# Will this change to a Trainium2 kernel pass its check?

The kernel runs 3 model parts in a row (vith, stable3, phimoe) on the 8 cores of one Trainium2 chip. It is written with Tile and Bass and kept as a source tree under src/, which a build step joins into one file. The check builds it, runs it in the instruction-level simulator with the race detector on, and compares the outputs with a reference. The source before the change passes.

## The change

~~~diff
--- a/src/common/sections.py
+++ b/src/common/sections.py
@@ -11,10 +11,10 @@
     ).split(),
     "second": (
         "eye low lowT sel eps st mv rcp y0 row3 rows4 w3 hn w_o3 cs sn P3a0 P3a1 P3b0 P3b1 part3 y1 qkT3 qk3 v3 mix3 inbox3 "
-        "mT3 rot turn h hall res slot places backs "
+        "mT3 rot turn h hall res "
     ).split(),
     "third": (
-        "eye sel colf y0 slot pick w_gate0 w_gate1 w_gate1b w_upm inbox3 w_dn_b w_dn_a0 w_dn_a1 hall y1b hid_rows sg hid4 hxT yx backs "
+        "eye sel colf y0 slot places pick w_gate0 w_gate1 w_gate1b w_upm inbox3 w_dn_b w_dn_a0 w_dn_a1 hall y1b hid_rows sg hid4 hxT yx backs "
         "res inbox4 y2 "
     ).split(),
 }
--- a/src/phimoe/order.py
+++ b/src/phimoe/order.py
@@ -1,5 +1,5 @@
 from src.common import warm
-from src.phimoe import experts, finish, load
+from src.phimoe import experts, finish, load, route
 from src.stable3 import finish as stable3_finish
 def first_pass(k, a, d, y1b):
     load.late(k)
@@ -11,13 +11,14 @@
     stable3_finish.send_tile(k, 0, y1b, a)
     d = experts.units(k, d)
     a, d = experts.down(k, a, d, lambda *x: finish.send_experts(k, *x))
+    d = route.backs(k, d)
     a = stable3_finish.fold_tile(k, 1, a)
     stable3_finish.send_tile(k, 1, y1b, a)
     return a, d
 def some(k):
     return k.t.w_upm[:, 0].rearrange("p b n -> p (b n)")[:, :512]
 def output(k, a, d, y2):
-    warm.keep_d(k, d, some(k), 8)
+    warm.keep_d(k, d, some(k), 6)
     for h in range(2):
         for i in range(2):
             d = finish.combine(k, h, i, d)
--- a/src/stable3/order.py
+++ b/src/stable3/order.py
@@ -4,7 +4,6 @@
 from src.phimoe import finish as phimoe_finish
 from src.phimoe import load as phimoe_load
 from src.phimoe import norm as phimoe_norm
-from src.phimoe import route
 from src.stable3 import attend, finish, out_proj, qkv
 from src.vith import finish as vith_finish
 from src.vith import order as vith_order
@@ -26,6 +25,8 @@
     u = t + 1
     def also(place, a, d):
         return extra[place](a, d) if place in extra else (a, d)
+    def idle(d):
+        warm.keep_d(k, d, k.t.w3[:, 9].rearrange("p s c -> p (s c)")[:, :512], 1)
     a = rows = qkv.project(k, "qk", t, a)
     qkv.rotate(k, t, rows)
     d = qkv.project(k, "v", t, d, by=k.dve)
@@ -46,11 +47,14 @@
         phimoe_norm.give_credit(k, a)
         k.w3_read = a
     a, d = also("v_u", a, d)
+    idle(d)
     a = weighed = weights(k, t, a, lifted)
+    idle(d)
     a = cols = qkv.columns(k, u, a)
     a, d = also("weights", a, d)
     d = mixed = attend.values(k, t, d, weighed)
     a, d = also("values", a, d)
+    idle(d)
     d = attend.row_max(k, u, 0, d, cols)
     a = flipped = out_proj.flip_mix(k, t, a, mixed)
     d = scored = attend.row_max(k, u, 1, d, cols)
@@ -66,6 +70,7 @@
     a, d = chunk(k, t, 3, a, d, flipped, 0)
     a = flipped = out_proj.flip_mix(k, u, a, mixed)
     a, d = also("last", a, d)
+    idle(d)
     for c in range(4):
         a, d = chunk(k, u, c, a, d, flipped, c % 2)
         if t == 0 and c == 0:
@@ -105,11 +110,9 @@
     def rows_out(a, d):
         finish.send_rows(k, y1)
         return a, d
-    def backs(a, d):
-        return a, route.backs(k, d)
     def norm(a, d):
         phimoe_norm.root(k, 9, rows[0])
         phimoe_norm.send(k, 9)
         return a, d
-    return pair(k, 2, a, d, v=fold_low, qk=fold_high, v_u=rows_out, weights=norm, last=backs)
+    return pair(k, 2, a, d, v=fold_low, qk=fold_high, v_u=rows_out, weights=norm)
 
~~~

## Review

The change moves the backs step from src/stable3/order.py to src/phimoe/order.py, moves the places tile from the second to the third section list, and drops slot and backs from the second list. Which lines in src/phimoe read or write the tiles backs, places, slot and pick?

~~~text
$ grep -rnE 'backs|places|t\.slot|T\.slot|pick|\bres\b' src/phimoe
src/phimoe/experts.py:12:            yield slot[:, 0, j * 128 : j * 128 + 128], T.hall[:, i, 4 * q + j :: 16], T.pick[:, i, :], i == 0, i == 1
src/phimoe/experts.py:110:        out, gate = k.t.yx[:, c * 512 : c * 512 + 512], k.t.slot[:, 1:]
src/phimoe/route.py:14:def places(k, d):
src/phimoe/route.py:33:    dve.tensor_scalar(T.slot[:, :1], ps[:, 128:129], 1.0, None, OP.add)
src/phimoe/route.py:48:            dve.tensor_scalar(T.pick[:, i, cols], row, T.route[:, c], T.chosen[:, c], OP.is_equal, OP.mult)
src/phimoe/route.py:49:            op = dve.tensor_scalar(T.pick_g[:, i, cols], row, T.route[:, c], T.gates_f[:, c], OP.is_equal, OP.mult)
src/phimoe/route.py:51:def flip_places(k, d):
src/phimoe/route.py:59:        op = pe.matmul(gates, T.pick_g[:, i, :], T.one_all[:, :1], start=i == 0, stop=i == 1)
src/phimoe/route.py:62:    dve.tensor_copy(T.slot[:, 1:], gates)
src/phimoe/route.py:63:    dve.tensor_copy(T.places[:], out).then_inc(s.d_free, 1)
src/phimoe/route.py:65:def backs(k, d):
src/phimoe/route.py:75:                op = pe.matmul(out, rows, T.places[:].rearrange("p i t -> p (i t)"), start=True, stop=True)
src/phimoe/route.py:78:        found = T.backs[:, r : r + 4].rearrange("p (b u) t -> p b (u t)", b=2)
src/phimoe/route.py:79:        dve.tensor_scalar(found, slot[:], T.slot[:, :1], None, OP.is_equal).then_inc(s.d_free, 1)
src/phimoe/route.py:87:        op = k.pe.transpose(out[:, i, :], k.t.pick_g[:, i, :], k.t.eye[:])
src/phimoe/plan.py:13:    "pick": (12224, (128, 2, 128), BF, 4, 8),
src/phimoe/plan.py:14:    "pick_g": (12736, (128, 2, 128), BF, 4, 8),
src/phimoe/plan.py:17:    "places": (14144, (16, 2, 128), BF, 4, 9),
src/phimoe/plan.py:32:    "backs": (50944, (128, 8, 256), BF, 7, 9),
src/phimoe/plan.py:34:    "res": (177152, (128, 2, 256), BF, 7, 9),
src/phimoe/finish.py:6:        dst, src = k.t.res[:, :, h * 128 : h * 128 + 128], k.t.y1[ROWS, h * 1024 : h * 1024 + 1024]
src/phimoe/finish.py:21:        op = pe.matmul(out, T.backs[:, r, i * 128 : i * 128 + 128], T.inbox4[:, h, r], start=r == 0, stop=r == 7)
src/phimoe/finish.py:24:    dve.tensor_tensor(T.y2[:, h, i], out, T.res[:, i, h * 128 : h * 128 + 128], OP.add).then_inc(s.d_free, 1)
~~~

The search showed tile entries in src/phimoe/plan.py, with byte offsets plus two further numbers such as 4, 9 for places and 7, 9 for backs. What are the offsets and lifetimes of all tiles in that plan?

~~~text
$ cat -n src/phimoe/plan.py | sed -n '1,60p'
1	from concourse import mybir
2	from src.common.types import BF, F32
3	from src.phimoe.config import PIECES
4	TENSORS = {
5	    "gates": (8352, (128, 2, 2), BF, 0, 8),
6	    "gates_all": (8896, (128, 2, 16), BF, 0, 8),
7	    "chosen_all": (8960, (128, 2, 16), BF, 4, 8),
8	    "gates_f": (11808, (128, 4), F32, 4, 8),
9	    "chosen": (11840, (128, 4), F32, 4, 8),
10	    "chosen_b": (11872, (128, 4), BF, 4, 8),
11	    "count": (11904, (128, 1), mybir.dt.int32, 4, 8),
12	    "route": (11936, (128, 72), F32, 4, 8),
13	    "pick": (12224, (128, 2, 128), BF, 4, 8),
14	    "pick_g": (12736, (128, 2, 128), BF, 4, 8),
15	    "place_b": (13248, (128, 2, 16), BF, 4, 8),
16	    "slot": (13312, (128, 2), F32, 4, 9),
17	    "places": (14144, (16, 2, 128), BF, 4, 9),
18	    "w_gate0": (75776, (128, 16, 448), BF, 3, 8),
19	    "w_gate1": (90112, (128, 12, 448), BF, 3, 8),
20	    "w_gate1b": (100864, (128, 4, 448), BF, 4, 8),
21	    "w_upm": (104448, (128, 2, 16, 448), BF, 4, 8),
22	    "w_dn_b": (62720, (128, 3, 2048), BF, 7, 8),
23	    "w_dn_a0": (190336, (128, 2, 2048), BF, 7, 8),
24	    "w_dn_a1": (39936, (128, 2, 2048), BF, 8, 8),
25	    "h": (58624, (64, 2048), BF, 7, 7),
26	    "hall": (31744, (128, 2, 2048), BF, 8, 8),
27	    "hid_rows": (4768, (128, 512), BF, 8, 8),
28	    "sg": (48128, (128, 448), F32, 8, 8),
29	    "hid4": (29696, (128, 4, 128), BF, 8, 8),
30	    "hxT": (25600, (128, 16, 128), BF, 8, 8),
31	    "yx": (16384, (128, 2048), BF, 8, 9),
32	    "backs": (50944, (128, 8, 256), BF, 7, 9),
33	    "inbox4": (200576, (128, 2, 8, 128), BF, 8, 9),
34	    "res": (177152, (128, 2, 256), BF, 7, 9),
35	    "y2": (199552, (128, 2, 2, 128), BF, 8, 9),
36	    "part4": (133120, (128, 2, 2048), BF, 8, 9),
37	    "yx2": (141312, (128, 2048), BF, 8, 9),
38	    "extra": (145408, (128, 2048), BF, 8, 9),
39	    "back2": (149504, (128, 256), BF, 8, 9),
40	}
41	EARLY = ["g_p", "b_p", "gates", "gates_all"]
42	FIRST = [f"gate0{i}" for i in range(PIECES)] + [f"gate1{i}" for i in range(PIECES - 2)]
43	MIDDLE = [f"gate1{i}" for i in range(PIECES - 2, PIECES)] + [f"up{x}{i}" for i in range(PIECES // 2 - 1) for x in range(2)]
44	MIDDLE_B = [f"up{x}{i}" for i in range(PIECES // 2 - 1, PIECES) for x in range(2)]
45	LATE_A0 = ["dn00", "dn01"]
46	LATE_B = [f"dn1{j}" for j in range(3)]
47	LATE_A1 = ["dn020", "dn021", "dn03", "dn13"]
~~~

The search in src/phimoe also showed that backs, from src/phimoe/route.py line 65, reads places and slot and writes backs (lines 75 to 79). What does backs wait for, and what counts does it raise?

~~~text
$ cat -n src/phimoe/route.py | sed -n '1,80p'
1	from src.common.stream import N
2	from src.common.types import AX, BF, OP
3	from src.phimoe.config import SLOTS
4	def choose(k, after_d):
5	    s, T, dve = k.s, k.t, k.dve
6	    for n in (N["gates"], N["gates_all"]):
7	        dve.wait_ge(s.ld[n % 16], 16 * (n // 16 + 1))
8	    dve.wait_ge(s.d_free, after_d)
9	    dve.tensor_scalar(T.chosen_all[:], T.gates_all[:], 0.0, None, OP.not_equal)
10	    dve.tensor_copy(T.gates_f[:], T.gates[:].rearrange("p i x -> p (i x)")).then_inc(s.gate, 1)
11	    dve.wait_ge(s.gate, 1)
12	    dve.tensor_scalar(T.chosen[:], T.gates_f[:], 0.0, None, OP.not_equal)
13	    dve.tensor_scalar(T.chosen_b[:], T.gates_f[:], 0.0, None, OP.not_equal).then_inc(s.gate, 1)
14	def places(k, d):
15	    s, T, pe, dve = k.s, k.t, k.pe, k.dve
16	    ps = k.pd[d % 2][:, 0]
17	    pe.wait_ge(s.gate, 2)
18	    pe.wait_ge(s.d_free, max(d - 1, 0))
19	    first, second = T.chosen_b[:, :2], T.chosen_b[:, 2:]
20	    pe.matmul(ps[:, 0:2], T.upper[:], first, start=True, stop=True)
21	    pe.matmul(ps[:, 2:4], T.upper[:], second, start=True, stop=False)
22	    pe.matmul(ps[:, 2:4], T.one_all[:], first, start=False, stop=True)
23	    for i in range(2):
24	        pe.matmul(ps[:, 72:88], T.one_all[:], T.chosen_all[:, i], start=i == 0, stop=i == 1)
25	    pe.matmul(ps[:, 8:72], T.one_all[:], T.upper[:, :64], start=True, stop=True)
26	    pe.matmul(ps[:, 96:112], T.upper[:], T.chosen_all[:, 0], start=True, stop=True)
27	    pe.matmul(ps[:, 112:128], T.upper[:], T.chosen_all[:, 1], start=True, stop=False)
28	    pe.matmul(ps[:, 112:128], T.one_all[:], T.chosen_all[:, 0], start=False, stop=True)
29	    for x in range(2):
30	        op = pe.matmul(ps[64 * x : 64 * x + 64, 128:129], T.upper[:, :SLOTS], T.one_all[:, :1], start=True, stop=True)
31	    op.then_inc(s.d_full, 1)
32	    dve.wait_ge(s.d_full, d + 1)
33	    dve.tensor_scalar(T.slot[:, :1], ps[:, 128:129], 1.0, None, OP.add)
34	    dve.scalar_tensor_tensor(T.place_b[:], ps[:, 96:128].rearrange("p (i x) -> p i x", i=2), 1.0, T.chosen_all[:], OP.add, OP.mult)
35	    dve.tensor_copy(T.route[:, :4], ps[:, :4])
36	    dve.tensor_reduce(T.count[:], ps[:, 72:88], AX.X, OP.max).then_inc(s.gate, 1)
37	    dve.tensor_copy(T.route[:, 8:], ps[:, 8:72]).then_inc(s.d_free, 1)
38	    dve.wait_ge(s.d_free, d + 1)
39	    seat(k).then_inc(s.gate, 1)
40	    return d + 1
41	def seat(k):
42	    T, dve = k.t, k.dve
43	    row = T.route[:, 8:]
44	    for i in range(2):
45	        for x in range(2):
46	            c = slice(2 * i + x, 2 * i + x + 1)
47	            cols = slice(x * SLOTS, x * SLOTS + SLOTS)
48	            dve.tensor_scalar(T.pick[:, i, cols], row, T.route[:, c], T.chosen[:, c], OP.is_equal, OP.mult)
49	            op = dve.tensor_scalar(T.pick_g[:, i, cols], row, T.route[:, c], T.gates_f[:, c], OP.is_equal, OP.mult)
50	    return op
51	def flip_places(k, d):
52	    s, T, pe, dve = k.s, k.t, k.pe, k.dve
53	    out, gates = flipped(k.pd[d % 2])[:16].rearrange("p (i t) -> p i t", i=2), k.pd[d % 2][:, 1, :1]
54	    pe.wait_ge(s.gate, 4)
55	    pe.wait_ge(s.d_free, max(d - 1, 0))
56	    for i in range(2):
57	        pe.transpose(out[:, i, :], T.place_b[:, i, :], T.eye[:])
58	    for i in range(2):
59	        op = pe.matmul(gates, T.pick_g[:, i, :], T.one_all[:, :1], start=i == 0, stop=i == 1)
60	    op.then_inc(s.d_full, 1)
61	    dve.wait_ge(s.d_full, d + 1)
62	    dve.tensor_copy(T.slot[:, 1:], gates)
63	    dve.tensor_copy(T.places[:], out).then_inc(s.d_free, 1)
64	    return d + 1
65	def backs(k, d):
66	    s, T, pe, dve = k.s, k.t, k.pe, k.dve
67	    for r in range(0, 8, 4):
68	        slot = k.pd[d % 2]
69	        pe.wait_ge(s.d_free, max(d - 1, 0))
70	        for u in range(4):
71	            for x in range(2):
72	                expert = 2 * (r + u) + x
73	                rows = T.eye[:16, expert : expert + 1].to_broadcast([16, SLOTS])
74	                out = slot[64 * x : 64 * x + 64, u // 2, u % 2 * 256 : u % 2 * 256 + 256]
75	                op = pe.matmul(out, rows, T.places[:].rearrange("p i t -> p (i t)"), start=True, stop=True)
76	        op.then_inc(s.d_full, 1)
77	        dve.wait_ge(s.d_full, d + 1)
78	        found = T.backs[:, r : r + 4].rearrange("p (b u) t -> p b (u t)", b=2)
79	        dve.tensor_scalar(found, slot[:], T.slot[:, :1], None, OP.is_equal).then_inc(s.d_free, 1)
80	        d += 1
~~~

Plan.py lists the offsets; route.backs waits on d_free and d_full and raises both twice. The change adds idle, which calls warm.keep_d on w3 column 9, at four places of pair in src/stable3/order.py. Which PSUM slot does warm.keep_d write, and behind which wait?

~~~text
$ cat -n src/common/warm.py | sed -n '1,40p'
1	def start(k, count):
2	    k.pe.wait_ge(k.s.cst, 2)
3	    k.pe.wait_ge(k.s.cst_d, 1)
4	    for _ in range(count):
5	        k.pe.matmul(k.pd[1][:, 0, :128], k.t.eye[:], k.t.eye[:], start=True, stop=True)
6	def keep_d(k, d, data, count):
7	    k.pe.wait_ge(k.s.d_free, max(d - 1, 0))
8	    for _ in range(count):
9	        k.pe.matmul(k.pd[d % 2][:, 0, :], k.t.eye[:], data, start=True, stop=True)
10	def table(k, fn):
11	    k.act.wait_ge(k.s.cst_d, 1)
12	    k.act.activation(k.t.mv[:, 0, 7:8], k.t.eps[:, 0:1], fn)
~~~

The added idle reads w3 on the tensor engine after the line of src/stable3/order.py where w3_read is fixed. Who uses w3_read, and which lines place, load or read w3?

~~~text
$ grep -rnE 'w3_read|\bw3\b|"w3"' src
src/stable3/order.py:47:        k.w3_read = a
src/stable3/plan.py:9:    "w3": (31744, (128, 10, 3, 320), BF, 2, 7),
src/stable3/weights.py:16:    dve.scalar_tensor_tensor(T.w3[:, j], T.raw3[:, :, 1, j, :], col(k, "g_s", 10 + j), tmp, OP.mult, OP.add).then_inc(s.cb_d, 1)
src/stable3/qkv.py:37:            pe.matmul(slot[:, u, :320], tokens, T.w3[:, j, x], start=j == 0, stop=False)
src/common/sections.py:5:        "bcol rows4 angles raw3 w3 tmp3 alln hn w_o3 gates gates_f chosen chosen_b count route pick pick_g place_b slot places gates_all "
src/common/sections.py:9:        "eye low lowT sel eps st mv rcp x1 inbox y0 n1 nT row3 rows4 w3 alln hn w_o3 w_upm cs sn P3a0 P3a1 P3b0 P3b1 part3 "
src/common/sections.py:13:        "eye low lowT sel eps st mv rcp y0 row3 rows4 w3 hn w_o3 cs sn P3a0 P3a1 P3b0 P3b1 part3 y1 qkT3 qk3 v3 mix3 inbox3 "
src/phimoe/load.py:46:    k.sp.wait_ge(k.s.a_full, k.w3_read)
~~~

After the change backs is written in first_pass, before combine in output. What does combine wait for before it reads T.backs on the tensor engine?

~~~text
$ cat -n src/phimoe/finish.py | sed -n '1,60p'
1	from src.common.exchange import GAIN, push, to_first
2	from src.common.types import OP
3	from src.phimoe.config import ROWS
4	def send_input(k):
5	    for h in range(2):
6	        dst, src = k.t.res[:, :, h * 128 : h * 128 + 128], k.t.y1[ROWS, h * 1024 : h * 1024 + 1024]
7	        push(k, dst, src, k.s.r_res, k.s.t_y, rearrange="R (i p) (S n) -> S (R p) i n", sizes={"i": 2, "S": 8})
8	def send_experts(k, h, after_a, after_d):
9	    k.pool.wait_ge(k.s.a_free, after_a)
10	    k.pool.wait_ge(k.s.d_free, after_d)
11	    src = k.t.yx[:, h * 1024 : h * 1024 + 1024]
12	    push(k, k.t.inbox4[:, h], src, (k.s.r_m, k.s.r_m2)[h], k.s.t_m, rearrange="R p (S n) -> S p R n", sizes={"S": 8})
13	def combine(k, h, i, d):
14	    s, T, pe, dve = k.s, k.t, k.pe, k.dve
15	    out = k.pd[d % 2][:, 0, :128]
16	    if i == 0:
17	        pe.wait_ge((s.r_m, s.r_m2)[h], GAIN)
18	        dve.wait_ge(s.r_res, 2 * GAIN)
19	    pe.wait_ge(s.d_free, max(d - 1, 0))
20	    for r in range(8):
21	        op = pe.matmul(out, T.backs[:, r, i * 128 : i * 128 + 128], T.inbox4[:, h, r], start=r == 0, stop=r == 7)
22	    op.then_inc(s.d_full, 1)
23	    dve.wait_ge(s.d_full, d + 1)
24	    dve.tensor_tensor(T.y2[:, h, i], out, T.res[:, i, h * 128 : h * 128 + 128], OP.add).then_inc(s.d_free, 1)
25	    return d + 1
26	def send_output(k, h, after_d, y2):
27	    k.pool.wait_ge(k.s.d_free, after_d)
28	    dst = y2[h][:, :].rearrange("(i p) (r n) -> r p i n", i=2, r=8)
29	    for rank, send in to_first(k):
30	        send(dst[rank], k.t.y2[:, h], (k.s.r_y20, k.s.r_y21)[h], k.s.t_y, own=False)
~~~

The w3_read search pointed to src/phimoe/load.py line 46, where sp waits on a_full. Which tile does that load overwrite, and does it land on the bytes of w3 column 9?

~~~text
$ cat -n src/phimoe/load.py | sed -n '1,70p'
1	import concourse.bass as bass
2	from src.common.exchange import GAIN, SENT
3	from src.common.stream import load
4	from src.phimoe import experts
5	from src.phimoe.config import PIECES
6	from src.phimoe.plan import FIRST, MIDDLE, MIDDLE_B
7	from src.vith.load import column
8	def early(k):
9	    column(k, "g_p", k.ins["phimoe_g_m"])
10	    column(k, "b_p", k.ins["phimoe_b_m"])
11	    gates = k.ins["phimoe_gates"].rearrange("(i p) x -> p i x", p=128)
12	    load(k, "gates", k.t.gates[:], gates[:, :, bass.ds(k.pid * 2, 2)])
13	    load(k, "gates_all", k.t.gates_all[:], gates)
14	def piece(k, n, x, i, window):
15	    T, m = k.t, 16 // PIECES
16	    w = k.ins[f"phimoe_w_{n}"][x].rearrange("(p j) n -> p j n", p=128)[:, m * i : m * i + m]
17	    load(k, f"{n}{x}{i}", experts.block(k, n, x, slice(m * i, m * i + m)), w, window=window)
18	def first(k, after_d):
19	    k.sp.wait_ge(k.s.d_full, after_d)
20	    k.sp.wait_ge(k.s.r_h22, GAIN)
21	    for name in FIRST:
22	        piece(k, "gate", int(name[4]), int(name[5]), 4)
23	def middle(k, after_a):
24	    k.sp.wait_ge(k.s.a_free, after_a)
25	    k.sp.wait_ge(k.s.cb_d, 10)
26	    k.sp.wait_ge(k.s.r_in0, 2 * GAIN)
27	    for name in MIDDLE:
28	        piece(k, name[:-2], int(name[-2]), int(name[-1]), 5)
29	def middle_b(k):
30	    k.sp.wait_ge(k.s.r_n1, GAIN)
31	    for name in MIDDLE_B:
32	        piece(k, "up", int(name[2]), int(name[3]), 5)
33	def late_a0(k):
34	    k.sp.wait_ge(k.s.hn, 4)
35	    for j in range(2):
36	        load(k, f"dn0{j}", k.t.w_dn_a0[:, j], k.ins["phimoe_w_down"][0, j * 128 : j * 128 + 128, :], window=4)
37	def late_b(k, after_d):
38	    t, w = k.t, k.ins["phimoe_w_down"]
39	    for sem in (k.s.t_p1, k.s.t_p2, k.s.t_q1):
40	        k.sp.wait_ge(sem, 2 * SENT)
41	    k.sp.wait_ge(k.s.d_full, after_d)
42	    for j in range(3):
43	        load(k, f"dn1{j}", t.w_dn_b[:, j], w[1, j * 128 : j * 128 + 128, :], window=4)
44	def late(k):
45	    t, w = k.t, k.ins["phimoe_w_down"]
46	    k.sp.wait_ge(k.s.a_full, k.w3_read)
47	    k.sp.wait_ge(k.s.r_h, GAIN)
48	    for h in range(2):
49	        cols = slice(h * 1024, h * 1024 + 1024)
50	        load(k, f"dn02{h}", t.w_dn_a1[:, 0, cols], w[0, 256:384, cols], window=8)
51	    for x in range(2):
52	        load(k, f"dn{x}3", t.w_dn_a1[64 * x : 64 * x + 64, 1], w[x, 384:, :], window=8)
~~~

src/phimoe/order.py runs experts.units and experts.down right before the new place of backs, and line 110 of src/phimoe/experts.py is known to use T.slot as the gate of yx. How does down count its uses of the d ring?

~~~text
$ cat -n src/phimoe/experts.py | sed -n '81,140p'
81	        pe.wait_ge(free, n)
82	        op = multiply(k, unit_pieces(k, slot, "gate", range(4 * q, 4 * q + 4)))
83	    op.then_inc(s.a_full, 1)
84	    act.wait_ge(s.a_full, a + 1)
85	    act.activation(T.sg[:], slot[:, 0, :UNITS], FN.Silu).then_inc(s.a_free, 1)
86	    return a + 1
87	def hidden(k, d, after_a):
88	    s, T, pe, dve = k.s, k.t, k.pe, k.dve
89	    pe.wait_ge(s.d_free, max(d - 1, 0))
90	    multiply(k, unit_pieces(k, k.pd[d % 2], "up")).then_inc(s.d_full, 1)
91	    dve.wait_ge(s.a_free, after_a)
92	    dve.wait_ge(s.d_full, d + 1)
93	    dve.tensor_tensor(T.hid_rows[:, :UNITS], T.sg[:], k.pd[d % 2][:, 0, :UNITS], OP.mult).then_inc(s.d_free, 1)
94	    return d + 1
95	def units(k, d):
96	    s = k.s
97	    k.pe.wait_ge(s.d_free, d)
98	    flip_units(k, k.pd[d % 2]).then_inc(s.d_full, 1)
99	    k.dve.wait_ge(s.d_full, d + 1)
100	    flipped_units(k, k.dve.tensor_copy, k.pd[d % 2]).then_inc(s.d_free, 1)
101	    return d + 1
102	def down(k, a, d, send):
103	    landed(k, k.pe, "dn13")
104	    k.pe.wait_ge(k.s.d_free, d)
105	    for c in range(4):
106	        eng, free, full, n, slot = ring(k, c + 1, a, d)
107	        k.pe.wait_ge(free, max(n - 1, 0))
108	        multiply(k, down_pieces(k, slot, c)).then_inc(full, 1)
109	        eng.wait_ge(full, n + 1)
110	        out, gate = k.t.yx[:, c * 512 : c * 512 + 512], k.t.slot[:, 1:]
111	        if eng is k.act:
112	            op = eng.activation(out, slot[:, 0, :], FN.Copy, scale=gate)
113	        else:
114	            op = eng.tensor_scalar(out, slot[:, 0, :], gate, None, OP.mult)
115	        op.then_inc(free, 1)
116	        a, d = a + c % 2, d + (c % 2 == 0)
117	        if c % 2:
118	            send(c // 2, a, d)
119	    return a, d
~~~

Experts.py answers: down counts two d uses and backs two more, while combine in finish.py line 19 waits only for d minus 1. That leaves the write of backs for r from 4 possibly uncovered. Does fold_tile, which stands between them, wait on the vector engine?

~~~text
$ cat -n src/stable3/finish.py | sed -n '1,60p'
1	from src.common.exchange import GAIN, credit, to_first
2	from src.common.fold import chunk, sums
3	from src.stable3.out_proj import arrived
4	def fold_rows(k, h, n):
5	    s, T, pe, rows = k.s, k.t, k.pe, slice(32, 64)
6	    eng, copy, free, full, ring = ((k.dve, k.dve.tensor_copy, s.d_free, s.d_full, k.pd), (k.act, k.act.copy, s.a_free, s.a_full, k.pa))[h]
7	    slot = ring[n % 2]
8	    for i in range(2):
9	        pe.wait_ge(arrived(k, i)[h], GAIN)
10	    pe.wait_ge(free, max(n - 1, 0))
11	    sums(k, slot, T.inbox3, 1280 * h, 320, last=False)
12	    for c in range(4):
13	        op = pe.matmul(slot[chunk(c), 0, :320], T.eye[:96, rows], T.y0[:, 320 * c : 320 * c + 320], start=False, stop=True)
14	    op.then_inc(full, 1)
15	    eng.wait_ge(full, n + 1)
16	    for c in range(4):
17	        lo = 1280 * h + 320 * c
18	        op = copy(T.y1[rows, lo : lo + 320], slot[chunk(c), 0, :320])
19	    op.then_inc(free, 1)
20	    return n + 1
21	def fold_tile(k, i, a):
22	    s, T, pe, act, slot = k.s, k.t, k.pe, k.act, k.pa[a % 2]
23	    pe.wait_ge(s.a_free, max(a - 1, 0))
24	    for h in range(2):
25	        pe.wait_ge(arrived(k, i)[h], 2 * GAIN)
26	        for c in range(4):
27	            out, lo = slot[chunk(c), h, :320], 320 * c
28	            pe.matmul(out, T.sel[:, i, :], T.inbox3[:, i, 1280 * h + lo : 1280 * h + lo + 320], start=True, stop=False)
29	            op = pe.matmul(out, T.eye[:96, 64:96], T.y0[:, lo : lo + 320], start=False, stop=True)
30	    op.then_inc(s.a_full, 1)
31	    act.wait_ge(s.a_full, a + 1)
32	    act.copy(T.y1b[:, i], slot[:, :, :320]).then_inc(s.a_free, 1)
33	    return a + 1
34	def give_credit(k, after_a, after_d):
35	    k.pool.wait_ge(k.s.a_free, after_a)
36	    k.pool.wait_ge(k.s.d_free, after_d)
37	    credit(k, k.s.cr2)
38	def send_rows(k, y1):
39	    dst = y1[:, :].rearrange("(i r p) n -> r i p n", i=2, r=8)
40	    for rank, send in to_first(k):
41	        send(dst[rank], k.t.y1[32:64, :], k.s.r_y10, k.s.t_y)
42	def send_tile(k, i, y1, after_a):
43	    k.pool.wait_ge(k.s.a_free, after_a)
44	    dst = y1[i][:, :].rearrange("(r p) (h c n) -> r c p h n", r=8, h=2, c=4)
45	    for rank, send in to_first(k):
46	        for c in range(4):
47	            lo = 32 * c + 16 * i
48	            send(dst[rank, c], k.t.y1b[lo : lo + 16, i], (k.s.r_y11, k.s.r_y12)[i], k.s.t_y, quarter=c)
~~~

Fold_tile waits on a_free, arrivals and a_full, not on DVE. Finish.py line 12 shows the inbox4 exchange raising r_m, on which combine waits. Does push in src/common/exchange.py, the file named by the imports, tie r_m to anything that follows backs on the same core?

~~~text
$ cat -n src/common/exchange.py | sed -n '1,60p'
1	from concourse.replica_groups import get_cc_xor_peer_info
2	from src.common.types import ALL
3	GAIN = 16
4	SENT = 16
5	TO_FIRST = 96
6	def hello(k):
7	    k.pool.remote_sem_update_broadcast(k.s.hello, k.s.t_cr, bir_kernel_barrier=ALL)
8	def push(k, dst, src, recv, sent, **pattern):
9	    k.pool.remote_dma_broadcast_einops(dst, src, recv, sent, **pattern)
10	def scatter_tile(k, inbox, part, recv, sent):
11	    push(k, inbox, part, recv, sent, rearrange="R (S p) n -> S (R p) n")
12	def credit(k, sem):
13	    k.pool.remote_sem_update_broadcast(sem, k.s.t_cr)
14	def to_first(k):
15	    for arm in k.pool.switch_core_id():
16	        rank = arm.logical % 8
17	        peer = get_cc_xor_peer_info(arm.logical, rank, node_id_4=arm.node_id_4)
18	        def send(dst, src, recv, sent, own=True, quarter=None):
19	            mask = peer.peer_dma_mask
20	            engines = mask.bit_count() if rank or own else 0
21	            if quarter is not None:
22	                bits = [e for e in range(16) if mask >> e & 1][quarter * engines // 4 : (quarter + 1) * engines // 4]
23	                mask = sum(1 << e for e in bits)
24	            if engines:
25	                k.pool.remote_dma(dst, src, recv, sent, peer.peer_pid, peer.peer_routing_id, mask)
26	            if quarter in (None, 3):
27	                if engines < SENT:
28	                    k.pool.sem_inc(sent, SENT - engines)
29	                if rank or not own:
30	                    k.pool.sem_inc(recv, TO_FIRST if rank else SENT)
31	        yield rank, send
~~~

Push broadcasts the source it is given, here yx, and send_experts issues it before backs, so r_m is not tied to backs. Does the check report the vector write of T.backs against the read in combine?

## Verdict

1. The change moves route.backs from pair(2) to first_pass, after experts.down, and adds idle matmuls on w3 column 9.
2. Idle and w3: column 9 is 31744+9*1920=49024, and 512 BF16 values end at 50048. w_dn_a1 ends at 39936+8192=48128, so the load after w3_read misses it. sg (48128 to 49920) overlaps, but act writes it behind a later a_full (experts.py 83-85).
3. Places and slot: lives 4 to 9 in plan.py; places is now listed in the third section. The Tile boundary code was not read.
4. Backs, the heaviest risk: with entry count D, the vector write of r 4 to 7 raises d_free to D+2. Before, experts.units on the tensor engine waited d_free >= d (line 97), long before combine. Now keep_d and combine(0,0) start at d=D+2 and wait only for D+1 (warm.py 7, finish.py 19), which covers r 0 to 3. fold_tile waits a_free, arrivals and a_full; r_m comes from yx sends, whose d_free wait precedes backs. Line 21 reads r 4 to 7 unordered.
5. The detector's clock rule was not read, but it likely counts only waits: data race.

Forecast: data race.

## The check

~~~text
tile_stack_vith_stable3_phimoe.py: 45 modules, 1943 lines
E   concourse.bass_interp.WorkerRaceCondition: Worker process crashed during simulation: 2 (exit code 1), 6 (exit code 1), 7 (exit code 1), 8 (exit code 1)
E   Worker 2 raised bass_rust.RaceCondition: Single-core race (core 1)
E   READ(timed_kernel/backs_200) without proper synchronization with prior op WRITE(timed_kernel/backs_200) which is DVE instruction #252, but this READ is only synchronized with DVE instructions through #251.
E   Prior Instruction I-13088 : DVE TensorScalarPtr wait:S[d_full]>=76 out=[dt.bfloat16@timed_kernel/backs_200_set+1024:[[2048, 128], [1, 1024]]] in=[dt.float32@pd1_set:[[1024, 128], [1, 1024]], dt.float32@timed_kernel/slot_184_set:[[2, 128], [1, 1]]] op0=AluOpType.is_equal reverse0=False op1=AluOpType.bypass reverse1=False apply_transpose=False is_tensor_scalar_addr=False is_scalar_tensor_tensor=False is_tensor_tensor_scan=False negate_second_output=False  update:S[d_free]++1 layer=timed_kernel
E   Current Instruction I-16391 :  PE Matmult out=[dt.float32@pd0_set:[[1024, 128], [1, 128]]] in=[dt.bfloat16@timed_kernel/inbox4_201_set+512:[[2048, 128], [1, 128]], dt.bfloat16@timed_kernel/backs_200_set+1024:[[2048, 128], [1, 128]]] start_tensor_calc=False stop_tensor_calc=False tile_size=(128, 128) tile_position=(0, 0)  layer=timed_kernel
E   Prior WRITE AP: PhysicalAccessPattern(ap=[[2048, 128], [1, 1024]], offset=1024, dtype=dt.bfloat16, dynamic_ap_info=None, memref='timed_kernel/backs_200', memsetref='timed_kernel/backs_200_set', shape_register=None, bass_ap=None)
E   Current READ AP: PhysicalAccessPattern(ap=[[2048, 128], [1, 128]], offset=1024, dtype=dt.bfloat16, dynamic_ap_info=None, memref='timed_kernel/backs_200', memsetref='timed_kernel/backs_200_set', shape_register=None, bass_ap=None)
E   Shadow view of prior WRITE:2145
E   Shadow view of current READ:929
E   Prior Instruction Traceback:
E     File "test_sim_stack_vith_stable3_phimoe.py", line 1161, in test_tile_stack_vith_stable3_phimoe
E       _rtest()
E     File "test_sim_stack_vith_stable3_phimoe.py", line 867, in test_tile_stack_vith_stable3_phimoe
E       _ret = tile_stack_vith_stable3_phimoe_kernel(tc, ins, outs)
E     File "src/main.py:13, in tile_stack_vith_stable3_phimoe_kernel
E       schedule__run(common_kernel__open_kernel(tc, ins, outs))
E     File "src/schedule.py:49, in schedule__run
E       a, d = phimoe_order__first_pass(k, a, d, y1[1:])
E     File "src/phimoe/order.py:14, in phimoe_order__first_pass
E       d = phimoe_route__backs(k, d)
E     File "src/phimoe/route.py:79, in phimoe_route__backs
E       dve.tensor_scalar(found, slot[:], T.slot[:, :1], None, common_types__OP.is_equal).then_inc(s.d_free, 1)
E   Current Instruction Traceback:
E     File "test_sim_stack_vith_stable3_phimoe.py", line 1161, in test_tile_stack_vith_stable3_phimoe
E       _rtest()
E     File "test_sim_stack_vith_stable3_phimoe.py", line 867, in test_tile_stack_vith_stable3_phimoe
E       _ret = tile_stack_vith_stable3_phimoe_kernel(tc, ins, outs)
E     File "src/main.py:13, in tile_stack_vith_stable3_phimoe_kernel
E       schedule__run(common_kernel__open_kernel(tc, ins, outs))
E     File "src/schedule.py:50, in schedule__run
E       a, d = phimoe_order__output(k, a, d, y2)
E     File "src/phimoe/order.py:24, in phimoe_order__output
E       d = phimoe_finish__combine(k, h, i, d)
E     File "src/phimoe/finish.py:21, in phimoe_finish__combine
E       op = pe.matmul(out, T.backs[:, r, i * 128 : i * 128 + 128], T.inbox4[:, h, r], start=r == 0, stop=r == 7)
E   caused by RuntimeError: in instruction I-16391: OpDebugInfo(OpDebugInfoData { op_name: None, tensorizer_id: None, filename: Some("tile_stack_vith_stable3_phimoe.py"), lineno: Some(677), bass_funcname: Some("phimoe_finish__combine"), kernel_name: Some("test_tile_stack_vith_stable3_phimoe:timed_kernel"), 
E   (The other workers' errors are in this exception's `raised`, and on stderr.)
1 failed
~~~

## Finding the cause

The check reports a single-core race, vector write at route.py line 79 against the tensor read at finish.py line 21, at element offset 1024 of backs. The remaining question is whether a tensor-engine wait for d_free of d, set after keep_d in output, orders the two and lets the rest of the run pass.

The message names DVE instruction #252, the second write of T.backs (route.py line 79, offset 1024, thus r 4 to 7), and a PE matmul of combine (finish.py line 21) ordered only through #251. With D the count on entry to backs, the two writes raise d_free to D+1 and D+2. The new line in first_pass of src/phimoe/order.py returns d=D+2, and fold_tile, on the other ring, send_tile, on the pool engine, and keep_d stand before combine. Both keep_d (warm.py line 7) and combine (finish.py line 19) wait for d-1=D+1, enough to free the PSUM slot but not to show the second write. In the old place, units waited for the full d before combine.

~~~diff
--- a/src/phimoe/order.py
+++ b/src/phimoe/order.py
@@ -19,6 +19,7 @@
     return k.t.w_upm[:, 0].rearrange("p b n -> p (b n)")[:, :512]
 def output(k, a, d, y2):
     warm.keep_d(k, d, some(k), 6)
+    k.pe.wait_ge(k.s.d_free, d)
     for h in range(2):
         for i in range(2):
             d = finish.combine(k, h, i, d)
~~~

The check likely passes: the tensor engine then waits for both vector writes of backs before combine, the increment it awaits depends on matmuls already issued, so no cycle arises, and the moved backs and the idle matmuls stay as the change placed them.

~~~text
tile_stack_vith_stable3_phimoe.py: 45 modules, 1944 lines
Relative error of output 0 in the simulator: 3.501e-03
Relative error of output 1 in the simulator: 5.018e-03
Relative error of output 2 in the simulator: 6.049e-03
1 passed
~~~

## Why

The change moved route.backs to first_pass in src/phimoe/order.py, after experts.down. The second vector write of the tile backs (src/phimoe/route.py line 79, r from 4 to 7) raises d_free to the d with which output starts. Both keep_d (src/common/warm.py line 7) and the first combine (src/phimoe/finish.py line 19) wait on the tensor engine for d_free of d minus 1. The failed run reports a RaceCondition between that write, DVE instruction #252, and the read at finish.py line 21, synchronized only through #251. The patched run adds one tensor-engine wait for d_free of d after keep_d, and passed.

In these runs, the read failed where the tensor-engine waits between backs and the first combine stopped one count short of the last backs write, and held where one of them reached or passed that count.

Read before the verdict: src/phimoe/plan.py:1-60, src/phimoe/route.py:1-80, src/common/warm.py:1-40, src/phimoe/finish.py:1-60, src/phimoe/load.py:1-70, src/phimoe/experts.py:81-140, src/stable3/finish.py:1-60, src/common/exchange.py:1-60.
